# Will this change to a Trainium2 kernel pass its check?

The kernel runs 3 model parts in a row (f5, fnetb, gmlpl) on the 8 cores of one Trainium2 chip. It is written with Tile and Bass and kept as a source tree under src/, which a build step joins into one file. The check builds it, runs it in the instruction-level simulator with the race detector on, and compares the outputs with a reference. The source before the change passes.

## The change

~~~diff
--- a/src/f5/norm2.py
+++ b/src/f5/norm2.py
@@ -1,29 +1,33 @@
 from concourse import mybir
 from src.f5.config import KD, OWN
 ALU, ACTF = mybir.AluOpType, mybir.ActivationFunctionType
+BY_DVE = 5
+def place(arena, k):
+    return arena.bank16(2 + (k >= BY_DVE), OWN, at=(k - BY_DVE * (k >= BY_DVE)) * OWN)
 def second_norm(nc, arena, s, b, consts, norm, ready, pulse):
     pulse(norm.last)
     norm.finish()
     pulse(norm.ready)
     norm.bias(b.nbias[0:OWN, 0, :])
-    s.wait(nc.vector, ready[0])
+    s.wait(nc.vector, ready[1])
     s.wait(nc.scalar, ready[1])
-    scaled = (norm.by_dve(b.xn1[:, 0:512], b.x1[:, 0:512]), norm.by_act(b.xn1[:, 512:], b.x1[:, 512:], b.nbias[0:OWN, 0, :]))
+    cut = BY_DVE * 128
+    scaled = (norm.by_dve(b.xn1[:, 0:cut], b.x1[:, 0:cut]), norm.by_act(b.xn1[:, cut:], b.x1[:, cut:], b.nbias[0:OWN, 0, :]))
     turned = []
     for k in range(KD):
-        if k % 4 == 0:
-            s.wait(nc.tensor, scaled[k // 4])
-        out = arena.bank16(2 + k // 4, OWN, at=(k % 4) * OWN)
+        if k in (0, BY_DVE):
+            s.wait(nc.tensor, scaled[k > 0])
+        out = place(arena, k)
         turned.append(s.up("pe", nc.tensor.transpose(out, b.xn1[:, k * 128 : (k + 1) * 128], consts.eye[0:OWN, 0:OWN])))
     mod, marks = b.mod, []
     for k in range(KD):
-        src = arena.bank16(2 + k // 4, OWN, at=(k % 4) * OWN)
+        src = place(arena, k)
         shift, scale = mod[:, 24 + k : 25 + k], mod[:, 32 + k : 33 + k]
-        if k < 4:
-            s.wait(nc.vector, turned[3])
+        if k < BY_DVE:
+            s.wait(nc.vector, turned[BY_DVE - 1])
             marks.append(s.up("dve", nc.vector.tensor_scalar(b.h2T[:, k, :], src, scale, shift, ALU.mult, ALU.add)))
         else:
-            s.wait(nc.scalar, turned[7])
+            s.wait(nc.scalar, turned[KD - 1])
             marks.append(s.up("act", nc.scalar.activation(b.h2T[:, k, :], src, ACTF.Identity, bias=shift, scale=scale)))
     return marks
 
--- a/src/fnetb/norm2.py
+++ b/src/fnetb/norm2.py
@@ -10,11 +10,15 @@
         if h == 1:
             stream.step(nc.vector)
     norm.finish()
-    pulse(norm.ready)
+    centred = []
+    for h in range(2):
+        at = slice(h * HALF_D, (h + 1) * HALF_D)
+        centred.append(s.up("dve", nc.vector.scalar_tensor_tensor(f.z[:, at], f.z[:, at], f.mv2[:, 0:1], f.gb[:, at], ALU.subtract, ALU.mult)))
+    pulse(centred[0])
     s.wait(nc.vector, norm.ready)
     for h in range(2):
         at = slice(h * HALF_D, (h + 1) * HALF_D)
-        s.wait(nc.vector, s.up("dve", nc.vector.scalar_tensor_tensor(f.z[:, at], f.z[:, at], f.mv2[:, 0:1], f.gb[:, at], ALU.subtract, ALU.mult)))
+        s.wait(nc.vector, centred[h])
         last = s.up("dve", nc.vector.scalar_tensor_tensor(out16[:, at], f.z[:, at], f.rstd2[:, :], f.bb[:, at], ALU.mult, ALU.add), *((out16,) if i == 0 else ()))
         if h == 0:
             pulse(last)
~~~

## Review

The diff moves the split in src/f5/norm2.py from 512 to 640 columns and hoists the centring in src/fnetb/norm2.py ahead of the wait on norm.ready. The centring follows norm.finish, reads f.mv2 and overwrites f.z; the change lets it run before the wait. Which file defines the class of norm, with finish, by_dve and by_act, and where is it used in src/?

~~~text
$ grep -rnE 'Norm\(|class Norm|second_norm|def finish|def pulse|pulse =|def by_dve|def by_act' src
src/gmlpl/norm.py:6:    norm = Norm(nc, s, EPS, g.stats[0:ROWS, :, :], g.mv[0:ROWS, :], g.rstd[0:ROWS, :], consts.minus_half[0:ROWS, :])
src/schedule.py:154:                        pulse = Pulse(nc, arena, s, consts, 0, WARM_STEP)
src/schedule.py:155:                        pulse.end(norm2.second_norm(nc, s, f, consts, 0, f.nx16[:, :], stream, pulse), WARM_SHARE)
src/schedule.py:168:                pulse = Pulse(nc, arena, s, consts, 0, WARM_STEP)
src/schedule.py:169:                ready = norm2.second_norm(nc, s, f, consts, 1, g.xcat[:, 0:768], stream, pulse)
src/common/norm.py:3:class Norm:
src/common/norm.py:9:    def finish(self):
src/common/norm.py:15:    def by_dve(self, out, x, mark=True):
src/common/norm.py:22:    def by_act(self, out, x, bias):
src/fnetb/layer.py:11:    norm = Norm(nc, s, EPS, f.stats[:, :, :], f.mv[:, :], f.rstd[:, :], consts.minus_half[:, :])
src/fnetb/layer.py:12:    pulse = Pulse(nc, arena, s, consts, 2, WARM_STEP)
src/fnetb/norm2.py:6:def second_norm(nc, s, f, consts, i, out16, stream, pulse):
src/fnetb/norm2.py:7:    norm = Norm(nc, s, EPS, f.stats2[:, :, :], f.mv2[:, :], f.rstd2[:, :], consts.minus_half[:, :])
src/f5/tail.py:6:    norm = Norm(nc, s, EPS, b.stats[0:OWN, 0, :, :], b.mv[0:OWN, 0, :], b.rstd[0:OWN, 0, :], consts.minus_half[0:OWN, :])
src/f5/tail.py:7:    pulse = Pulse(nc, arena, s, consts, 4, WARM_STEP)
src/f5/tail.py:9:    marks = norm2.second_norm(nc, arena, s, b, consts, norm, ready, pulse)
src/f5/norm2.py:4:def second_norm(nc, arena, s, b, consts, norm, ready, pulse):
src/f5/front.py:9:    first = FirstNorm(nc, arena, s, b, consts, 0)
src/f5/front.py:23:    first, norms = FirstNorm(nc, arena, s, b, consts, 2), {}
src/f5/ln1.py:11:        norm = Norm(nc, s, EPS, stats[:, n, :, :], mv[:, n, :], rstd[:, n, :], self.consts.minus_half[:, :])
src/f5/ln1.py:19:        self.norm = Norm(self.nc, self.s, EPS, None, mv[:, n, :], rstd[:, n, :], self.consts.minus_half[:, :])
src/f5/ln1.py:29:    def finish_by_act(self, a):
~~~

The grep places class Norm in src/common/norm.py, and fnetb/norm2.py line 7 hands it f.mv2 and f.rstd2. How does that module order the statistics, the mean in f.mv2 and the reciprocal deviation in f.rstd2, and on which engines?

~~~text
$ cat -n src/common/norm.py | sed -n '1,60p'
1	from concourse import mybir
2	ALU, ACTF = mybir.AluOpType, mybir.ActivationFunctionType
3	class Norm:
4	    def __init__(self, nc, s, eps, parts, mv, rstd, minus_half):
5	        self.nc, self.s, self.eps = nc, s, eps
6	        self.parts, self.mv, self.rstd, self.minus_half = parts, mv, rstd, minus_half
7	    def part(self, j, x):
8	        self.last = self.s.up("dve", self.nc.vector.bn_stats(out=self.parts[:, j, :], in_=x))
9	    def finish(self):
10	        nc, s, mv = self.nc, self.s, self.mv
11	        s.wait(nc.vector, self.last)
12	        s.wait(nc.vector, s.up("dve", nc.vector.bn_aggr(out=mv[:, 0:2], in_=self.parts)))
13	        s.wait(nc.gpsimd, s.up("dve", nc.vector.tensor_scalar_add(mv[:, 1:2], mv[:, 1:2], self.eps)))
14	        self.ready = s.up("pool", nc.gpsimd.tensor_tensor(self.rstd, mv[:, 1:2], self.minus_half, ALU.pow))
15	    def by_dve(self, out, x, mark=True):
16	        self.s.wait(self.nc.vector, self.ready)
17	        ins = self.nc.vector.tensor_scalar(out, x, self.mv[:, 0:1], self.rstd, ALU.subtract, ALU.mult)
18	        return self.s.up("dve", ins)
19	    def bias(self, out):
20	        self.s.wait(self.nc.vector, self.ready)
21	        self.biased = self.s.up("dve", self.nc.vector.tensor_scalar(out, self.mv[:, 0:1], -1.0, self.rstd, ALU.mult, ALU.mult))
22	    def by_act(self, out, x, bias):
23	        self.s.wait(self.nc.scalar, self.biased)
24	        return self.s.up("act", self.nc.scalar.activation(out, x, ACTF.Identity, bias=bias, scale=self.rstd))
~~~

Norm.finish makes the vector engine wait for bn_aggr at line 12, so the vector instructions issued after that wait find the mean written; the gpsimd pow gives norm.ready. Hazards so far: an early overwrite of f.z, and the bank and semaphore order in f5. What does src/f5/tail.py pass as ready, and where do the marks go?

~~~text
$ cat -n src/f5/tail.py | sed -n '1,60p'
1	from src.common.norm import Norm
2	from src.common.warm import Pulse
3	from src.f5 import ffn, norm2, oproj
4	from src.f5.config import EPS, OWN, WARM_STEP
5	def run(nc, arena, s, b, consts, cols, stream):
6	    norm = Norm(nc, s, EPS, b.stats[0:OWN, 0, :, :], b.mv[0:OWN, 0, :], b.rstd[0:OWN, 0, :], consts.minus_half[0:OWN, :])
7	    pulse = Pulse(nc, arena, s, consts, 4, WARM_STEP)
8	    ready = oproj.project_out(nc, arena, s, b, consts, norm, stream, pulse)
9	    marks = norm2.second_norm(nc, arena, s, b, consts, norm, ready, pulse)
10	    hidden = ffn.up(nc, arena, s, b, cols, marks)
11	    s.at(hidden[-1], *arena.banks(2, 4, 6))
12	    ffn.down(nc, arena, s, b, consts, ffn.READ_BY_FNET, {0: ready[0], 512: ready[1]}, hidden)
13	    s.keep(b.mixR[:, :, :], *b.w_up.all(), b.xn1[:, :], b.h2T[:, :, :], b.x_own[:, :], b.mod[:, :], cols.cols[:, :], consts.all[:, :], by="pe act dve")
14	    s.keep(b.stats[:, :, :, :], b.mv[:, :, :], b.rstd[:, :, :], b.nbias[:, :, :], consts.minus_half[:, :], by="pe act dve pool")
15	def rest(nc, arena, s, b, consts):
16	    ffn.down(nc, arena, s, b, consts, ffn.REST, {})
~~~

tail.py line 11 ties arena.banks(2, 4, 6) to the mark hidden[-1], and line 10 passes marks to ffn.up. The banks are an open point. Which lines of src/ define the helpers up, wait, keep and bank16 and the class Pulse?

~~~text
$ grep -rnE 'def (up|wait|keep|bank16|bank|arrive|end|__call__|step)\b|class ' src
src/gmlpl/plan.py:3:class Buffers:
src/common/norm.py:3:class Norm:
src/common/warm.py:12:class Pulse:
src/common/warm.py:15:    def __call__(self, mark, n=None):
src/common/warm.py:18:    def end(self, mark, n):
src/common/section.py:3:class Section:
src/common/section.py:6:    def up(self, line, ins, *final):
src/common/section.py:14:    def wait(self, engine, *marks):
src/common/section.py:20:    def keep(self, *tensors, by):
src/common/section.py:29:class Sections:
src/common/arena.py:9:class Region:
src/common/arena.py:17:class Arena:
src/common/arena.py:26:    def bank(self, b, cols=BANK, rows=128, at=0):
src/common/arena.py:29:    def bank16(self, b, cols=2 * BANK, rows=128, at=0):
src/common/stream.py:2:class Stream:
src/common/stream.py:21:    def step(self, engine):
src/common/consts.py:18:class Consts:
src/common/columns.py:2:class Columns:
src/common/pieces.py:3:class Rows:
src/common/pieces.py:15:class Cols:
src/fnetb/partial.py:10:def arrive(nc, s, f, h, recv, norm, pulse):
src/fnetb/plan.py:4:class Buffers:
src/fnetb/ffn.py:5:def up(nc, arena, s, f, cols, i, marks):
src/build.py:43:class Module:
src/build.py:112:            self.edit(n.lineno, line.index(n.name.encode(), line.index(b"class " if isinstance(n, ast.ClassDef) else b"def ", n.col_offset) + 4), n.name, self.prefix + n.name)
src/f5/plan.py:4:class Buffers:
src/f5/attention.py:9:class Attention:
src/f5/ffn.py:6:def up(nc, arena, s, b, cols, marks):
src/f5/ln1.py:4:class FirstNorm:
src/f5/ln1.py:42:    def keep(self, by):
~~~

The helpers were located by the grep, bank16 in arena.py. How does src/common/arena.py turn a bank number, columns and the at offset into memory?

~~~text
$ cat -n src/common/arena.py | sed -n '1,60p'
1	from concourse import mybir
2	F32, BF16 = mybir.dt.float32, mybir.dt.bfloat16
3	BANK = 512
4	def nbytes(shape, dtype):
5	    n = 4 if dtype == F32 else 2
6	    for s in shape[1:]:
7	        n *= s
8	    return (n + 31) // 32 * 32
9	class Region:
10	    def __init__(self, at, size):
11	        self.at, self.end, self.next = at, at + size, at
12	    def take(self, shape, dtype):
13	        at = self.next
14	        self.next += nbytes(shape, dtype)
15	        assert self.next <= self.end, f"region overflows by {self.next - self.end} bytes"
16	        return at
17	class Arena:
18	    def __init__(self, nc, size):
19	        self.nc = nc
20	        block = nc.alloc_sbuf_tensor("arena", [128, size], mybir.dt.uint8)
21	        self.base, self.size = nc.lookup_mloc(block).addr, size
22	        self.psum = [nc.alloc_psum_tensor(f"banks{i}", [128, 2 * BANK], F32) for i in range(4)]
23	    def place(self, name, at, shape, dtype=BF16):
24	        assert 0 <= at and at + nbytes(shape, dtype) <= self.size, (name, at)
25	        return self.nc.alloc_sbuf_tensor_at(name, list(shape), dtype, offset=self.base + at)
26	    def bank(self, b, cols=BANK, rows=128, at=0):
27	        at += (b % 2) * BANK
28	        return self.psum[b // 2][:rows, at : at + cols]
29	    def bank16(self, b, cols=2 * BANK, rows=128, at=0):
30	        at += (b % 2) * 2 * BANK
31	        return self.psum[b // 2][:, :].bitcast(BF16)[:rows, at : at + cols]
32	    def banks(self, *numbers):
33	        return [self.psum[i][:, :] for i in sorted({b // 2 for b in numbers})]
~~~

tail.py line 10 hands the marks of second_norm to ffn.up, whose order across engines changes with the split. Which marks does src/f5/ffn.py wait for before each read of b.h2T, and which banks does it write?

~~~text
$ cat -n src/f5/ffn.py | sed -n '1,60p'
1	from concourse import mybir
2	from src.f5.config import D, KD, KF, OWN
3	from src.f5.oproj import gated, rows_times
4	ACTF = mybir.ActivationFunctionType
5	READ_BY_FNET, REST = ((0, 0, 512), (1, 512, 768)), ((1, 768, 1024),)
6	def up(nc, arena, s, b, cols, marks):
7	    hidden = []
8	    for g in range(4):
9	        out = arena.bank(4 + g, 4 * OWN)
10	        for j in range(4):
11	            f, dst = 4 * g + j, out[:, j * OWN : (j + 1) * OWN]
12	            for k in range(KD):
13	                if f == 0:
14	                    s.wait(nc.tensor, marks[k])
15	                last = nc.tensor.matmul(dst, b.w_up.at(k, f * 128, (f + 1) * 128), b.h2T[:, k, :], start=k == 0, stop=k == KD - 1)
16	        s.wait(nc.scalar, s.up("pe", last))
17	        for j in range(4):
18	            f = 4 * g + j
19	            gelu = nc.scalar.activation(b.hidT[:, f, :], out[:, j * OWN : (j + 1) * OWN], ACTF.Gelu_apprx_tanh, bias=cols.col("b_up", f))
20	        hidden.append(s.up("act", gelu))
21	    return hidden
22	def down(nc, arena, s, b, consts, pieces, free, hidden=None):
23	    bias = b.rows[:, D : 2 * D]
24	    for bank, first, last in pieces:
25	        out = arena.bank(bank, last - first, rows=OWN, at=first - 512 * bank)
26	        wait = (lambda k: k % 4 == 0 and s.wait(nc.tensor, hidden[k // 4])) if first == 0 else None
27	        s.wait(nc.tensor, free.get(first))
28	        ins = rows_times(nc, out, slice(first, last), lambda k: b.hidT[:, k, :], lambda k: b.w_down[k], KF, bias, consts.ones, wait)
29	        s.wait(nc.vector, s.up("pe", ins))
30	        y, final = (b.y[:, first:last], (b.y[:, :],) * (last == 768)) if last <= 768 else (b.y_rest[:, :], (b.y_rest[:, :],))
31	        gated(nc, s, y, out, b.gates[:, 1, first:last], b.x1[:, first:last], final)
32	    s.keep(b.hidT[:, :, :], *b.w_down.all(), b.rows[:, :], consts.ones[:, :], b.x1[:, :], b.gates[:, :, :], *arena.banks(0, 1), by="pe dve")
~~~

PE waits on every mark k at ffn.py line 14. tail.py line 8 shows that ready comes from oproj.project_out, and the change replaces ready[0] with ready[1] on the vector engine. Which engines raise the two marks and which halves of b.x1 do they cover?

~~~text
$ cat -n src/f5/oproj.py | sed -n '1,60p'
1	from concourse import mybir
2	from src.common.warm import warm
3	from src.f5.config import D, KD, OWN, WARM_NORM
4	ALU = mybir.AluOpType
5	def rows_times(nc, out, at, lhsT, rhs, n, bias, ones, wait=None):
6	    for k in range(n):
7	        if wait:
8	            wait(k)
9	        nc.tensor.matmul(out, lhsT(k), rhs(k)[:, at], start=k == 0, stop=False)
10	    return nc.tensor.matmul(out, ones[:, 0:OWN], bias[:, at], start=False, stop=True)
11	def gated(nc, s, out, psum, gate, add, final=()):
12	    s.wait(nc.vector, s.up("dve", nc.vector.tensor_tensor(gate, psum, gate, ALU.mult)))
13	    return s.up("dve", nc.vector.tensor_tensor(out, gate, add, ALU.add), *final)
14	def project_out(nc, arena, s, b, consts, norm, stream, pulse):
15	    halves = []
16	    for h in range(2):
17	        at = slice(h * 512, (h + 1) * 512)
18	        out = arena.bank(h, 512, rows=OWN)
19	        halves.append(s.up("pe", rows_times(nc, out, at, lambda k: b.mixR[:, k, :], lambda k: b.w_o[k], KD, b.rows[:, 0:D], consts.ones), *(b.w_o.all() if h else ())))
20	        if h == 0:
21	            stream.step(nc.tensor)
22	    warm(nc, arena, consts, 4, WARM_NORM)
23	    marks = []
24	    for h in range(2):
25	        at = slice(h * 512, (h + 1) * 512)
26	        s.wait(nc.vector, halves[h])
27	        marks.append(gated(nc, s, b.x1[:, at], arena.bank(h, 512, rows=OWN), b.gates[:, 0, at], b.x_own[:, at]))
28	        pulse(marks[h])
29	        s.wait(nc.vector, marks[h])
30	        norm.part(h, b.x1[:, at])
31	    return marks
~~~

project_out waits on marks[1] at line 29, so columns 512 to 639 of b.x1 are ordered. The lines of f5/norm2.py in the diff use OWN for the offsets inside banks 2 and 3. What value does the constant OWN have in src/?

~~~text
$ grep -rnE '^(from .*config|.*\b(OWN|KD|HALF_D|WARM_NORM|WARM_STEP)\b.*=[^=])' src
src/gmlpl/norm.py:3:from src.gmlpl.config import EPS, ROWS, WARM_HEADS
src/gmlpl/config.py:3:KD, KF, KT = D // 128, MINE // 128, T // 128
src/gmlpl/total.py:1:from src.gmlpl.config import KT, ROWS
src/gmlpl/tables.py:2:from src.gmlpl.config import KT, T
src/gmlpl/project.py:2:from src.gmlpl.config import KD, KF, KT, MINE, T
src/gmlpl/gate.py:3:from src.gmlpl.config import EPS, KF, KT, T, WARM_STATS
src/gmlpl/plan.py:2:from src.gmlpl.config import D, KD, KF, KT, MINE, ROWS, T
src/gmlpl/plan.py:8:        lay(Region(behind, zones["ffn"][0] + zones["ffn"][1] - behind), w_v=([128, KD, MINE], BF16), w_u=([128, KD, MINE], BF16), w_out=([128, KF, D], BF16),
src/gmlpl/plan.py:11:        lay(Region(*zones["act"]), hT=([128, KD, T], BF16), v=([128, KT, MINE], BF16), vn=([128, KT, MINE], BF16), uT=([128, KF, T], BF16),
src/schedule.py:10:from src.f5.config import BLOCK, D, WARM_MIX, WARM_MOD
src/schedule.py:14:from src.fnetb.config import WARM_END as FN_WARM_END
src/schedule.py:15:from src.fnetb.config import WARM_MIX as FN_WARM_MIX
src/schedule.py:16:from src.fnetb.config import WARM_SHARE, WARM_SPREAD, WARM_STEP
src/schedule.py:22:from src.gmlpl.config import MINE, WARM_PARTS
src/fnetb/norm1.py:2:from src.fnetb.config import D, MINE
src/fnetb/mix.py:2:from src.fnetb.config import HALF_D, KH, MINE, SLOTS
src/fnetb/partial.py:2:from src.fnetb.config import HALF_D
src/fnetb/config.py:3:KD, KF, SLOTS = D // 128, HALF_FF // 128, T // MINE
src/fnetb/config.py:6:HALF_D = D // 2
src/fnetb/config.py:7:WARM_MIX, WARM_NORM, WARM_END, WARM_STEP, WARM_SHARE, WARM_SPREAD = 20, 5, 12, 5, 4, 6
src/fnetb/layer.py:4:from src.fnetb.config import EPS, WARM_NORM, WARM_STEP
src/fnetb/norm2.py:4:from src.fnetb.config import EPS, HALF_D
src/fnetb/plan.py:3:from src.fnetb.config import D, HALF_D, HALF_FF, KD, KF, KH, MINE, SLOTS
src/fnetb/plan.py:15:        lay(Region(*zones["act"]), x0=([128, SLOTS, HALF_D], BF16), mixp0=([128, HALF_D], BF16), mixp1=([128, HALF_D], BF16),
src/fnetb/plan.py:16:            mixr0=([128, HALF_D], BF16), mixr1=([128, HALF_D], BF16), uT=([128, KH, 2 * MINE], BF16), z=([128, D], F32), zn=([128, D], BF16),
src/fnetb/plan.py:17:            xT=([128, KD, MINE], BF16), hT=([128, KF, MINE], BF16), part0=([128, HALF_D], BF16), part1=([128, HALF_D], BF16),
src/fnetb/plan.py:18:            recv0=([128, HALF_D], BF16), recv1=([128, HALF_D], BF16), res=([128, D], F32))
src/fnetb/vectors.py:1:from src.fnetb.config import D, HALF_D
src/fnetb/vectors.py:15:                last = nc.tensor.matmul(arena.bank(pair + h, HALF_D), consts.ones[:, :], f.rows[:, at : at + HALF_D], start=part == parts[0], stop=part == parts[-1])
src/fnetb/ffn.py:3:from src.fnetb.config import HALF_D, KD, KF, MINE
src/f5/config.py:3:OWN, BLOCK, BLOCKS = 96, 32, 3
src/f5/config.py:4:KD, KF, KT = D // 128, FF // 128, T // 128
src/f5/config.py:8:WARM_MOD, WARM_ROPE, WARM_MIX, WARM_NORM, WARM_END = 22, 14, 22, 12, 0
src/f5/config.py:9:WARM_STEP = 7
src/f5/tail.py:4:from src.f5.config import EPS, OWN, WARM_STEP
src/f5/norm2.py:2:from src.f5.config import KD, OWN
src/f5/norm2.py:16:        out = arena.bank16(2 + k // 4, OWN, at=(k % 4) * OWN)
src/f5/norm2.py:20:        src = arena.bank16(2 + k // 4, OWN, at=(k % 4) * OWN)
src/f5/project.py:4:from src.f5.config import E, KD, KT, T, WARM_ROPE
src/f5/front.py:3:from src.f5.config import KT, WARM_TURN
(54 lines in all)
~~~

Norm.finish lets the centring start while tensor_scalar_add on column 1 of f.mv2 may still run. The overlap of unwaited accesses on one engine decides this hazard. Which files in lib/concourse hold the race detector of the simulator?

~~~text
$ grep -rnE '[Rr]ace.?[Dd]etect|class .*Race' lib/concourse
(library or docs, not printed)
~~~

OWN is 96, so five blocks of 96 bf16 columns stay inside one bank. The grep pointed to lib/concourse/race_detector.pyi. At which granularity and for which pairs does it report conflicts, including PsumBankConflict?

~~~text
$ cat -n lib/concourse/race_detector.pyi | sed -n '1,75p'
(library or docs, not printed)
~~~

The detector stub names bank conflicts and hangs but no byte granularity. Which stub lines state the footprint of an access, by bytes or by coarser blocks?

~~~text
$ grep -rnE 'class AccessFootprint|byte_mask|overlap|footprint' lib/concourse/memory_access_tracker.pyi
(library or docs, not printed)
~~~

The grep pointed to memory_access_tracker.pyi lines 2 to 20. Does that stub resolve footprints as strided subregions, separating columns 0 and 1 of f.mv2?

~~~text
$ cat -n lib/concourse/memory_access_tracker.pyi | sed -n '1,60p'
(library or docs, not printed)
~~~

For a tile in SBUF or PSUM the stub gives a footprint in partitions and in bytes, both with strides, so columns 0 and 1 of f.mv2 are likely seen as apart. Does the changed kernel pass the check?

## Verdict

1. src/f5/norm2.py: DVE normalises 640 columns, so it reads 512 to 639 of b.x1. oproj.py line 29 already makes DVE wait for marks[1], and the new wait names ready[1].
2. Transposes 0 to 4 need columns 0 to 639 and wait for scaled[0]; 5 to 7 wait for scaled[1]. PE order keeps the rest.
3. PSUM: OWN is 96; 5*96=480 bf16 columns fit the 1024 of bank 2, and 3*96=288 fit bank 3. DVE waits for turned[4], ACT for turned[7], so neither reads a bank while PE writes it. The pulse uses bank 4, ffn.up banks 4 to 7.
4. ffn.py line 14 waits for each marks[k], whichever engine raised it; hidden[-1] follows.
5. src/fnetb/norm2.py: centring runs before the wait for norm.ready. Norm.finish line 12 orders the mean, line 11 the bn_stats reads.
6. The weightiest risk is reading f.mv2 column 0 while tensor_scalar_add writes column 1: the stub gives on-chip footprints strided bytes within a partition, so likely no conflict.
7. f.rstd2 is read after the kept wait; each half of f.z after centred[h]. Passes.

Forecast: passes.

## The check

~~~text
tile_stack_f5_fnetb_gmlpl.py: 41 modules, 1484 lines
Relative error of output 0 in the simulator: 2.489e-03
Relative error of output 1 in the simulator: 4.616e-03
Relative error of output 2 in the simulator: 6.190e-03
1 passed
~~~

## What the pass rests on

The check passed with relative errors of 2.489e-03, 4.616e-03 and 6.190e-03, so the answer held. In src/f5/norm2.py the boundary of bank 2 moved from block 3 to block 4 together with the wait of DVE. Does the kernel still pass when that wait names turned[3], as before the change?

The wait of the vector engine for turned[BY_DVE - 1] makes DVE start reading bank 2 only after PE has written its last block there, block 4 at columns 384 to 479. With turned[3], transpose 4 is ordered with no DVE read of bank 2: PE may write the bank while DVE reads block 0, and block 4 itself is read without a wait for its write. The race detector should report a bank conflict or a data race between PE and DVE in src/f5/norm2.py.

~~~diff
--- a/src/f5/norm2.py
+++ b/src/f5/norm2.py
@@ -24,7 +24,7 @@
         src = place(arena, k)
         shift, scale = mod[:, 24 + k : 25 + k], mod[:, 32 + k : 33 + k]
         if k < BY_DVE:
-            s.wait(nc.vector, turned[BY_DVE - 1])
+            s.wait(nc.vector, turned[3])
             marks.append(s.up("dve", nc.vector.tensor_scalar(b.h2T[:, k, :], src, scale, shift, ALU.mult, ALU.add)))
         else:
             s.wait(nc.scalar, turned[KD - 1])
~~~

The build should succeed and the run should stop with a RaceCondition, likely PsumBankConflict, between the PE transpose of block 4 and a DVE tensor_scalar read of bank 2 in src/f5/norm2.py.

~~~text
tile_stack_f5_fnetb_gmlpl.py: 41 modules, 1484 lines
E   concourse.bass_interp.WorkerRaceCondition: Worker process crashed during simulation: 1 (exit code 1), 2 (exit code 1), 3 (exit code 1), 4 (exit code 1), 5 (exit code 1), 6 (exit code 1), 7 (exit code 1), 8 (exit code 1)
E   Worker 1 raised bass_rust.PsumBankConflict: PSUM bank conflict (core 0): DVE READ(banks1) and the earlier PE WRITE(banks1) both use PSUM bank 2, partitions 0-31, and nothing orders them: the earlier instruction is PE instruction #488 and engine DVE is only synchronized with PE instructions through #487. Two engines may not access one 2048-byte PSUM bank within the same 32-partition quadrant at the same time, reads included and whether or not their bytes overlap (here partitions 0-127 on PE and 0-127 on DVE): the bank is one single-ported RAM per partition and the hardware does not arbitrate. On trn2 the NEFF runs to completion and NRT reports TRAINIUM_NC_ERROR_TYPE_PSUM_COLLISION (NRT_EXEC_COMPLETED_WITH_ERR, code 1004), a colliding read can return corrupted data and a colliding Activation or DVE write is mostly dropped; measured for every pairing of a PE write, an Activation read or write and a DVE read or write in one block, clean across quadrants and across banks. Order the two with a semaphore wait, or put them on different banks. (neuron-cc's scheduler fences such pairs, in 
E   Prior Instruction I-1387 :  PE Matmult out=[dt.bfloat16@banks1_set+384:[[2048, 128], [1, 96]]] in=[dt.bfloat16@timed_kernel/tables_96_set:[[400, 96], [1, 96]], dt.bfloat16@timed_kernel/f5_xn1_144_set+512:[[1024, 96], [1, 128]]] start_tensor_calc=True stop_tensor_calc=True is_transpose=True tile_size=(128, 128) tile_position=(0, 0)  update:S[pe_0]++1 layer=timed_kernel
E   Current Instruction I-1393 : DVE TensorScalarPtr wait:S[pe_0]>=58 out=[dt.bfloat16@timed_kernel/f5_h2T_145_set:[[768, 128], [1, 96]]] in=[dt.bfloat16@banks1_set:[[2048, 128], [1, 96]], dt.float32@timed_kernel/f5_mod_167_set+32:[[48, 128], [1, 1]], dt.float32@timed_kernel/f5_mod_167_set+24:[[48, 128], [1, 1]]] op0=AluOpType.mult reverse0=False op1=AluOpType.add reverse1=False apply_transpose=False is_tensor_scalar_addr=False is_scalar_tensor_tensor=False is_tensor_tensor_scan=False negate_second_output=False  update:S[dve_0]++1 layer=timed_kernel
E   Prior WRITE AP: PhysicalAccessPattern(ap=[[2048, 128], [1, 96]], offset=384, dtype=dt.bfloat16, dynamic_ap_info=None, memref='banks1', memsetref='banks1_set', shape_register=None, bass_ap=None)
E   Current READ AP: PhysicalAccessPattern(ap=[[2048, 128], [1, 96]], offset=0, dtype=dt.bfloat16, dynamic_ap_info=None, memref='banks1', memsetref='banks1_set', shape_register=None, bass_ap=None)
E   Prior Instruction Traceback:
E     File "test_sim_stack_f5_fnetb_gmlpl.py", line 1161, in test_tile_stack_f5_fnetb_gmlpl
E       _rtest()
E     File "test_sim_stack_f5_fnetb_gmlpl.py", line 867, in test_tile_stack_f5_fnetb_gmlpl
E       _ret = tile_stack_f5_fnetb_gmlpl_kernel(tc, ins, outs)
E     File "src/main.py:16, in tile_stack_f5_fnetb_gmlpl_kernel
E       schedule__run(tc, ins, outs)
E     File "src/schedule.py:115, in schedule__run
E       f5_tail__run(nc, arena, s, b, consts, cols, stream)
E     File "src/f5/tail.py:9, in f5_tail__run
E       marks = f5_norm2__second_norm(nc, arena, s, b, consts, norm, ready, pulse)
E     File "src/f5/norm2.py:21, in f5_norm2__second_norm
E       turned.append(s.up("pe", nc.tensor.transpose(out, b.xn1[:, k * 128 : (k + 1) * 128], consts.eye[0:f5_config__OWN, 0:f5_config__OWN])))
E   Current Instruction Traceback:
E     File "test_sim_stack_f5_fnetb_gmlpl.py", line 1161, in test_tile_stack_f5_fnetb_gmlpl
E       _rtest()
E     File "test_sim_stack_f5_fnetb_gmlpl.py", line 867, in test_tile_stack_f5_fnetb_gmlpl
E       _ret = tile_stack_f5_fnetb_gmlpl_kernel(tc, ins, outs)
E     File "src/main.py:16, in tile_stack_f5_fnetb_gmlpl_kernel
E       schedule__run(tc, ins, outs)
E     File "src/schedule.py:115, in schedule__run
E       f5_tail__run(nc, arena, s, b, consts, cols, stream)
E     File "src/f5/tail.py:9, in f5_tail__run
E       marks = f5_norm2__second_norm(nc, arena, s, b, consts, norm, ready, pulse)
E     File "src/f5/norm2.py:28, in f5_norm2__second_norm
E       marks.append(s.up("dve", nc.vector.tensor_scalar(b.h2T[:, k, :], src, scale, shift, f5_norm2__ALU.mult, f5_norm2__ALU.add)))
E   (The other workers' errors are in this exception's `raised`, and on stderr.)
1 failed
~~~

## Why

In src/f5/norm2.py the change puts five transposes into bank 2 instead of four, and the wait of DVE moves with them to turned[BY_DVE - 1], the mark of block 4. The changed kernel passed. With that wait set back to turned[3], all else equal, the run stopped with PsumBankConflict: nothing ordered the DVE read of block 0, at offset 0 of banks1, with the PE transpose of block 4, at offset 384. In src/fnetb/norm2.py, Norm.finish makes DVE wait for bn_aggr, which writes the mean, before the hoisted centring, and the wait for norm.ready still precedes the use of f.rstd2; the runs do not isolate this part. The DVE reads of bank 2 held where their wait named the last transpose into that bank, and failed where it named the one before.

Read before the verdict: src/common/norm.py:1-60, src/f5/tail.py:1-60, src/common/arena.py:1-60, src/f5/ffn.py:1-60, src/f5/oproj.py:1-60, lib/concourse/race_detector.pyi:1-75, lib/concourse/memory_access_tracker.pyi:1-60.
